# Will this change to a Trainium2 kernel pass its check?

The kernel runs 3 model parts in a row (vith, stable3, phimoe) on the 8 cores of one Trainium2 chip. It is written with Tile and Bass and kept as a source tree under src/, which a build step joins into one file. The check builds it, runs it in the instruction-level simulator with the race detector on, and compares the outputs with a reference. The source before the change passes.

## The change

~~~diff
--- a/src/common/consts.py
+++ b/src/common/consts.py
@@ -5,6 +5,7 @@
     "low": (256, (128, 128), BF, 0, 8),
     "lowT": (512, (128, 128), BF, 0, 8),
     "one_row": (768, (1, 128), BF, 0, 8),
+    "rows4": (13760, (128, 128), BF, 0, 8),
     "sel": (1024, (128, 2, 32), BF, 0, 8),
     "cols": (1152, (128, 117), BF, 0, 8),
     "colf": (1408, (128, 117), F32, 0, 8),
@@ -30,11 +31,15 @@
     dve.memset(t.eps[:, 1:2], -0.5)
     dve.memset(t.one_row[:], 1.0)
     dve.memset(t.sel[:], 0.0)
+    dve.memset(t.rows4[:], 0.0)
+    dve.memset(t.bcol[:], 0.0)
     dve.memset(t.v[:, :, :, 80:81], 1.0).then_inc(s.cst_d, 1)
 def make_sel(k):
     t, s, dve = k.t, k.s, k.dve
     dve.wait_ge(s.cst, 2)
     dve.wait_ge(s.cst_d, 1)
+    for c in range(4):
+        dve.memset(t.rows4[32 * c : 32 * c + 1, :], 1.0)
     with k.nc.allow_low_precision("sums of 0 and 1"):
         for i in range(2):
             op = dve.tensor_reduce(t.sel[:, i, i * 16 : i * 16 + 16], t.eye[:].rearrange("p (r q) -> p q r", q=16), AX.X, OP.add)
--- a/src/common/sections.py
+++ b/src/common/sections.py
@@ -2,7 +2,7 @@
     "main": (
         "eye low lowT one_row sel cols colf eps st mv rcp upper one_all zero b_qkv row_qkv hT xn w_raw w_qkv xs qk v "
         "qkT P w_o w_up w_down own b_o b_down xo got mix mT h2 h2T x1 all2 hid0 hid1 part0 part1 part2 inbox y0 n1 nT row3 "
-        "acc3 angles raw3 w3 tmp3 alln hn w_o3 gates gates_f chosen chosen_b count route pick pick_g back w_gate w_gate_b "
+        "bcol rows4 angles raw3 w3 tmp3 alln hn w_o3 gates gates_f chosen chosen_b count route pick pick_g back w_gate0 w_gate1 w_gate1b "
         "w_upm cs sn P3a0 P3a1 P3b0 P3b1 part3 y1 qkT3 qk3 v3 mix3 inbox3 mT3 rot turn w_dn_b w_dn_a h hall y1b hid_rows "
         "sg hid4 hxT yx gates_all chosen_all backs0 backs1 res inbox4 "
     ).split(),
--- a/src/common/sems.py
+++ b/src/common/sems.py
@@ -10,7 +10,7 @@
     "hn",
     "gate",
     "xo",
-    "r_mix", "r_h20", "r_h21", "r_h22", "r_h23",
+    "r_mix", "r_h20", "r_h21", "r_h22",
     "r_in0", "r_in1", "r_in2", "r_in3", "r_m",
     "r_n1", "r_n2", "r_h", "r_b", "r_res",
     "r_y00", "r_y01", "r_y10", "r_y11", "r_y20", "r_y21",
--- a/src/phimoe/experts.py
+++ b/src/phimoe/experts.py
@@ -18,13 +18,20 @@
         else:
             op = eng.tensor_scalar(k.t.hxT[:, b, :], ps, col(k, "g_p", b), col(k, "b_p", b), OP.mult, OP.add)
     return op
+def block(k, n, x, b):
+    T = k.t
+    if n == "up":
+        return T.w_upm[:, x, b]
+    if x == 0:
+        return T.w_gate0[:, b]
+    if isinstance(b, slice):
+        return T.w_gate1[:, b] if b.start < 12 else T.w_gate1b[:, b.start - 12 : b.stop - 12]
+    return T.w_gate1[:, b] if b < 12 else T.w_gate1b[:, b - 12]
 def unit_pieces(k, slot, n, blocks=range(16)):
-    T = k.t
     for b in blocks:
-        w = T.w_upm[:, b] if n == "up" else T.w_gate[:, b] if b < 14 else T.w_gate_b[:, b - 14]
         for x in range(2):
-            rows, cols = slice(64 * x, 64 * x + 64), slice(UNITS * x, UNITS * x + UNITS)
-            yield slot[rows, 0, :UNITS], T.hxT[:, b, rows], w[:, cols], b == 0, b == 15
+            rows = slice(64 * x, 64 * x + 64)
+            yield slot[rows, 0, :UNITS], k.t.hxT[:, b, rows], block(k, n, x, b), b == 0, b == 15
 def flip_units(k, slot):
     out = blocks(slot, 5, 128)
     for j, lo in enumerate((0, 128, 256, 384, 320)):
--- a/src/phimoe/load.py
+++ b/src/phimoe/load.py
@@ -1,7 +1,9 @@
 import concourse.bass as bass
 from src.common.exchange import GAIN, SENT
 from src.common.stream import load
-from src.phimoe.config import PIECES, UNITS
+from src.phimoe import experts
+from src.phimoe.config import PIECES
+from src.phimoe.plan import FIRST
 from src.vith.load import column
 def early(k):
     column(k, "g_p", k.ins["phimoe_g_m"])
@@ -12,20 +14,19 @@
 def piece(k, n, x, i, window):
     T, m = k.t, 16 // PIECES
     w = k.ins[f"phimoe_w_{n}"][x].rearrange("(p j) n -> p j n", p=128)[:, m * i : m * i + m]
-    blocks = T.w_upm[:, m * i : m * i + m] if n == "up" else T.w_gate[:, m * i : m * i + m] if i < PIECES - 1 else T.w_gate_b[:]
-    load(k, f"{n}{x}{i}", blocks[:, :, x * UNITS : x * UNITS + UNITS], w, window=window)
+    load(k, f"{n}{x}{i}", experts.block(k, n, x, slice(m * i, m * i + m)), w, window=window)
 def first(k, after_d):
     k.sp.wait_ge(k.s.d_full, after_d)
-    for n, (i, x) in enumerate((i, x) for i in range(PIECES - 1) for x in range(2)):
-        if n == 9:
-            k.sp.wait_ge(k.s.r_h23, 2 * GAIN)
-        piece(k, "gate", x, i, 16 if n < 9 else 2)
-def middle(k, after_d):
-    k.sp.wait_ge(k.s.d_free, after_d)
+    for n, name in enumerate(FIRST):
+        if n == 5:
+            k.sp.wait_ge(k.s.r_h22, GAIN)
+        piece(k, "gate", int(name[4]), int(name[5]), 16 if n < 5 else 2)
+def middle(k, after_a):
+    k.sp.wait_ge(k.s.a_free, after_a)
     k.sp.wait_ge(k.s.cb_d, 10)
     k.sp.wait_ge(k.s.r_in0, 2 * GAIN)
-    for x in range(2):
-        piece(k, "gate", x, PIECES - 1, 3)
+    for i in range(PIECES - 2, PIECES):
+        piece(k, "gate", 1, i, 3)
     for i in range(2):
         for x in range(2):
             piece(k, "up", x, i, 3)
--- a/src/phimoe/order.py
+++ b/src/phimoe/order.py
@@ -12,7 +12,7 @@
     a = experts.units(k, a, d)
     a, d = experts.down(k, a, d)
     finish.send_experts(k, a, d)
-    warm.keep_d(k, d, k.t.w_upm[:, 0, :512], 18)
+    warm.keep_d(k, d, k.t.w_upm[:, 0].rearrange("p b n -> p (b n)")[:, :512], 24)
     return a, d
 def output(k, a, d, y2):
     for i in range(2):
--- a/src/phimoe/plan.py
+++ b/src/phimoe/plan.py
@@ -13,9 +13,10 @@
     "pick": (12224, (128, 2, 128), BF, 4, 8),
     "pick_g": (12736, (128, 2, 128), BF, 4, 8),
     "back": (13248, (128, 256), BF, 4, 8),
-    "w_gate": (75776, (128, 14, 896), BF, 3, 8),
-    "w_gate_b": (100864, (128, 2, 896), BF, 4, 8),
-    "w_upm": (104448, (128, 16, 896), BF, 4, 8),
+    "w_gate0": (75776, (128, 16, 448), BF, 3, 8),
+    "w_gate1": (90112, (128, 12, 448), BF, 3, 8),
+    "w_gate1b": (100864, (128, 4, 448), BF, 4, 8),
+    "w_upm": (104448, (128, 2, 16, 448), BF, 4, 8),
     "w_dn_b": (62720, (128, 3, 2048), BF, 7, 8),
     "w_dn_a": (31744, (128, 4, 2048), BF, 8, 8),
     "h": (58624, (64, 2048), BF, 7, 7),
@@ -36,8 +37,8 @@
     "back2": (156672, (128, 256), BF, 8, 9),
 }
 EARLY = ["g_p", "b_p", "gates", "gates_all"]
-FIRST = [f"gate{x}{i}" for i in range(PIECES - 1) for x in range(2)]
-MIDDLE = [f"gate{x}{PIECES - 1}" for x in range(2)] + [f"up{x}{i}" for i in range(2) for x in range(2)]
+FIRST = [f"gate0{i}" for i in range(PIECES)] + [f"gate1{i}" for i in range(PIECES - 2)]
+MIDDLE = [f"gate1{i}" for i in range(PIECES - 2, PIECES)] + [f"up{x}{i}" for i in range(2) for x in range(2)]
 MIDDLE_B = [f"up{x}{i}" for i in range(2, PIECES) for x in range(2)]
 LATE_B = [f"dn1{j}" for j in range(3)]
 LATE_A = [f"dn0{j}" for j in range(3)] + ["dn03", "dn13"]
--- a/src/schedule.py
+++ b/src/schedule.py
@@ -7,7 +7,7 @@
 from src.vith import order as vith
 def settle(k):
     s, pool = k.s, k.pool
-    vith_sends = (s.t_mix, 1), (s.t_h2, 6), (s.t_n, 2), (s.t_p0, 2), (s.t_p1, 2), (s.t_p2, 2)
+    vith_sends = (s.t_mix, 1), (s.t_h2, 3), (s.t_n, 2), (s.t_p0, 2), (s.t_p1, 2), (s.t_p2, 2)
     other_sends = (s.t_q0, 4), (s.t_q1, 4), (s.t_h, 1), (s.t_m, 1), (s.t_y, 7), (s.t_cr, 3), (s.hello, 1)
     for sem, n in vith_sends + other_sends:
         pool.wait_ge(sem, SENT * n)
--- a/src/stable3/order.py
+++ b/src/stable3/order.py
@@ -31,9 +31,9 @@
     rows = a
     a = qkv.project(k, "v", t, a)
     qkv.rotate(k, t, rows)
-    a, d = also("v", a, d)
     qkv.project(k, "qk", u, a + 1, range(5))
     cols = qkv.columns(k, t, a)
+    d = also("columns", a, d)[1]
     if t == 0:
         warm.table(k, FN.Exp)
     a = rows = qkv.project(k, "qk", u, a + 1, range(5, 10))
@@ -42,6 +42,7 @@
     a = qkv.project(k, "v", u, a)
     if t == 2:
         phimoe_load.late(k, a)
+    a, d = also("v", a, d)
     qkv.rotate(k, u, rows)
     d = lifted = attend.lift_tile(k, t, d, scored)
     a = weighed = weights(k, t, a, lifted)
@@ -53,14 +54,14 @@
     a, d = also("mix", a, d)
     a, d = chunk(k, t, 0, a, d, flipped)
     d = lifted = attend.lift_tile(k, u, d, scored)
-    a, d = chunk(k, t, 1, a, d, flipped)
     if t == 0:
         k.act.wait_ge(k.s.t_p0, 2 * SENT)
+    a, d = chunk(k, t, 1, a, d, flipped)
     a = weighed = weights(k, u, a, lifted)
-    for c in (2, 3):
-        a, d = chunk(k, t, c, a, d, flipped)
+    a, d = chunk(k, t, 2, a, d, flipped)
     d = mixed = attend.values(k, u, d, weighed)
     a, d = also("values", a, d)
+    a, d = chunk(k, t, 3, a, d, flipped)
     a = flipped = out_proj.flip_mix(k, u, a, mixed)
     for c in range(4):
         a, d = chunk(k, u, c, a, d, flipped)
@@ -81,7 +82,7 @@
         d = vith_order.fold(k, 2, d)
         phimoe_load.late_b(k, d)
         return a, d
-    a, d = pair(k, 0, a, d, v=tokens, weights=down(0), mix=down(1), values=last)
+    a, d = pair(k, 0, a, d, columns=tokens, weights=down(0), mix=down(1), values=last)
     for u, n in ((1, 2), (0, 1)):
         vith_finish.send_rows(k, y0, u, n)
     route.send(k)
@@ -89,11 +90,11 @@
 def second(k, a, d, y1):
     rows = []
     def fold(a, d):
-        for h in range(2):
-            a = finish.fold_rows(k, 0, h, a)
-            rows.append(a)
-        finish.give_credit(k, a)
-        phimoe_finish.send_input(k, a)
+        a = finish.fold_rows(k, 0, len(rows), a)
+        rows.append(a)
+        if len(rows) == 2:
+            finish.give_credit(k, a)
+            phimoe_finish.send_input(k, a)
         return a, d
     def norm(a, d):
         phimoe_norm.root(k, 9, rows)
@@ -101,7 +102,7 @@
     def send(a, d):
         phimoe_norm.send(k, 9)
         return a, d
-    a, d = pair(k, 2, a, d, scores=fold, weights=norm, mix=send)
+    a, d = pair(k, 2, a, d, scores=fold, v=fold, weights=norm, mix=send)
     finish.send_first(k, y1, rows[1])
     return a, d
 
--- a/src/stable3/plan.py
+++ b/src/stable3/plan.py
@@ -1,7 +1,7 @@
 from src.common.types import BF, F32
 TENSORS = {
-    "row3": (9856, (1, 2, 480), BF, 2, 7),
-    "acc3": (11776, (1, 2, 480), F32, 2, 3),
+    "row3": (9856, (128, 2, 480), BF, 2, 7),
+    "bcol": (11776, (128, 20, 32), BF, 0, 2),
     "cs": (15616, (128, 4, 20), BF, 0, 7),
     "sn": (15776, (128, 4, 20), BF, 0, 7),
     "angles": (15936, (128, 2, 4, 10), BF, 0, 7),
--- a/src/stable3/qkv.py
+++ b/src/stable3/qkv.py
@@ -39,7 +39,7 @@
     if js[-1] < KT - 1:
         return n
     for u, x in enumerate(parts):
-        op = pe.matmul(slot[:, u, :320], T.one_row[:], T.row3[:, :, x * 160 : x * 160 + 160], start=False, stop=True)
+        op = pe.matmul(slot[:, u, :320], T.rows4[:], T.row3[:, :, x * 160 : x * 160 + 160], start=False, stop=True)
     op.then_inc(s.a_full, 1)
     act.wait_ge(s.cst_d, 3)
     act.wait_ge(s.a_full, n + 1)
--- a/src/stable3/weights.py
+++ b/src/stable3/weights.py
@@ -1,7 +1,6 @@
 from src.common.consts import COLS, col
 from src.common.stream import N
 from src.common.types import FN, OP
-PARTS = ((0, 8), (8, 20))
 def combine(k, j):
     s, T, act, dve = k.s, k.t, k.act, k.dve
     if j == 0:
@@ -15,24 +14,23 @@
     act.activation(tmp, T.raw3[:, :, 0, j, :], FN.Copy, scale=col(k, "g_s", j)).then_inc(s.cb_a, 1)
     dve.wait_ge(s.cb_a, j + 1)
     dve.scalar_tensor_tensor(T.w3[:, j], T.raw3[:, :, 1, j, :], col(k, "g_s", 10 + j), tmp, OP.mult, OP.add).then_inc(s.cb_d, 1)
-def bias_part(k, i, d):
-    s, T, pe, dve = k.s, k.t, k.pe, k.dve
-    ps = k.pd[d % 2]
-    lo, hi = PARTS[i]
-    if i == 0:
-        for n in ("b_s", "q0", "q1", "k0", "k1", "v0", "v1"):
-            pe.wait_ge(s.ld[N[n] % 16], 16 * (N[n] // 16 + 1))
-    pe.wait_ge(s.d_free, max(d - 1, 0))
+def bias_columns(k):
+    n = N["b_s"]
+    k.dve.wait_ge(k.s.ld[n % 16], 16 * (n // 16 + 1))
+    lo = COLS["b_s"][0]
+    k.dve.tensor_copy(k.t.bcol[:, :, 0], k.t.cols[:, lo : lo + 20])
+def bias(k, a):
+    s, T, pe, act, slot = k.s, k.t, k.pe, k.act, k.pa[a % 2]
+    pe.wait_ge(s.colf, 3)
+    for n in ("q0", "q1", "k0", "k1", "v0", "v1"):
+        pe.wait_ge(s.ld[N[n] % 16], 16 * (N[n] // 16 + 1))
+    pe.wait_ge(s.a_free, max(a - 1, 0))
     for b in range(2):
-        for n in range(lo, hi):
-            c = COLS["b_s"][0] + n
-            op = pe.matmul(ps[:1, b, :480], T.cols[:, c : c + 1], T.raw3[:, :, n // 10, n % 10, b * 160 : b * 160 + 160], start=n == lo, stop=n == hi - 1)
-    op.then_inc(s.d_full, 1)
-    dve.wait_ge(s.d_full, d + 1)
-    if i == 0:
-        dve.tensor_copy(T.acc3[:], ps[:1, :, :480]).then_inc(s.d_free, 1)
-    else:
-        dve.wait_ge(s.d_free, d)
-        dve.tensor_tensor(T.row3[:], ps[:1, :, :480], T.acc3[:], OP.add).then_inc(s.d_free, 1)
-    return d + 1
+        for n in range(20):
+            rows = slice(32 * (n % 4), 32 * (n % 4) + 32)
+            op = pe.matmul(slot[rows, b, :480], T.bcol[:, n, :], T.raw3[:, :, n // 10, n % 10, b * 160 : b * 160 + 160], start=n < 4, stop=n >= 16)
+    op.then_inc(s.a_full, 1)
+    act.wait_ge(s.a_full, a + 1)
+    act.copy(T.row3[:], slot[:, :, :480]).then_inc(s.a_free, 1)
+    return a + 1
 
--- a/src/vith/mlp.py
+++ b/src/vith/mlp.py
@@ -7,34 +7,32 @@
     return (k.t.hid0, k.t.hid1)[g % 2]
 def part(k, m):
     return ((k.t.part0[:], k.s.t_p0), (k.t.part1[:], k.s.t_p1), (k.t.part2[:], k.s.t_p2))[m % 3]
-def up(k, g, u, f, a, tiles):
+def up(k, g, u, f, a):
     s, T, pe = k.s, k.t, k.pe
-    lo, hi = tiles.start, tiles.stop
-    ps = k.pa[a % 2][:, 0, : 128 * (hi - lo)]
+    ps = k.pa[a % 2][:, 0, :256]
     if f == 0:
-        pe.wait_ge((s.r_h20, s.r_h22, s.r_h23)[g], GAIN * (1 if g == 0 else 2))
-        if g == 0 and lo:
-            pe.wait_ge(s.r_h21, GAIN)
+        pe.wait_ge((s.r_h20, s.r_h21, s.r_h22)[g], GAIN)
         pe.wait_ge(s.ld[N["w_up"] % 16], 16 * (N["w_up"] // 16 + 1))
     pe.wait_ge(s.a_free, max(a - 1, 0))
     for j in range(KT):
-        tokens = T.all2[:, 2 * u + lo : 2 * u + hi, :, j, :]
+        tokens = T.all2[:, u, :, j].rearrange("p r i q -> p i r q")
         op = pe.matmul(ps, T.w_up[:, j, f::HID], tokens, start=j == 0, stop=j == KT - 1)
     op.then_inc(s.a_full, 1)
     k.act.wait_ge(s.a_full, a + 1)
-    k.act.activation(hidden(k, g)[:, f, 128 * lo : 128 * hi], ps, FN.Gelu_apprx_tanh, bias=col(k, "b_up", f)).then_inc(s.a_free, 1)
+    k.act.activation(hidden(k, g)[:, f, :], ps, FN.Gelu_apprx_tanh, bias=col(k, "b_up", f)).then_inc(s.a_free, 1)
     return a + 1
 def down(k, g, i, a, d, after_a):
     s, T, pe = k.s, k.t, k.pe
     m = 2 * g + i
     room, sent = part(k, m)
-    pe.wait_ge(s.a_free, after_a)
     pe.wait_ge(s.ld[N["w_down"] % 16], 16 * (N["w_down"] // 16 + 1))
     for eng, free, full, n, ps, c in ((k.act, s.a_free, s.a_full, a, k.pa[a % 2], 0), (k.dve, s.d_free, s.d_full, d, k.pd[d % 2], 1)):
         pe.wait_ge(free, max(n - 1, 0))
         for h in range(2):
             lo = c * 640 + h * 320
             for f in range(HID):
+                if c == h == 0:
+                    pe.wait_ge(s.a_free, after_a - HID + 1 + f)
                 op = pe.matmul(ps[:, h, :320], hidden(k, g)[:, f, i * 128 : i * 128 + 128], T.w_down[:, f, lo : lo + 320], start=f == 0, stop=f == HID - 1)
         op.then_inc(full, 1)
         eng.wait_ge(full, n + 1)
--- a/src/vith/norm2.py
+++ b/src/vith/norm2.py
@@ -29,11 +29,11 @@
     k.act.wait_ge(s.a_full, a + 1)
     k.dve.wait_ge(s.d_full, d + 1)
     for j in range(10):
-        ps = (halves[0][:, j] if j < 4 else halves[1][:, j - 4]).rearrange("p (t q) -> p t q", t=6)
+        ps = (halves[0][:, j] if j < 4 else halves[1][:, j - 4]).rearrange("p (u i q) -> p u i q", u=3, i=2)
         if j < 4:
-            op = k.act.activation(T.h2T[:, :, j, :], ps, FN.Identity, scale=col(k, "g_m", j), bias=col(k, "b_m", j))
+            op = k.act.activation(T.h2T[:, :, j], ps, FN.Identity, scale=col(k, "g_m", j), bias=col(k, "b_m", j))
         else:
-            op = k.dve.tensor_scalar(T.h2T[:, :, j, :], ps, col(k, "g_m", j), col(k, "b_m", j), OP.mult, OP.add)
+            op = k.dve.tensor_scalar(T.h2T[:, :, j], ps, col(k, "g_m", j), col(k, "b_m", j), OP.mult, OP.add)
         if j in (3, 9):
             op.then_inc((s.a_free, s.d_free)[j == 9], 1)
     return a + 1, d + 1
@@ -41,7 +41,6 @@
     s, T = k.s, k.t
     k.pool.wait_ge(s.a_free, after_a)
     k.pool.wait_ge(s.d_free, after_d)
-    for u, recv in zip(GROUPS, ((s.r_h20, s.r_h21), (s.r_h22, s.r_h22), (s.r_h23, s.r_h23))):
-        for i in range(2):
-            push(k, T.all2[:, 2 * u + i], T.h2T[:, 2 * u + i], recv[i], s.t_h2, repeat="R p j q -> S p R j q")
+    for u, recv in zip(GROUPS, (s.r_h20, s.r_h21, s.r_h22)):
+        push(k, T.all2[:, u], T.h2T[:, u], recv, s.t_h2, repeat="R p j i q -> S p R j i q")
 
--- a/src/vith/order.py
+++ b/src/vith/order.py
@@ -73,6 +73,7 @@
     first = d = attend.lift_half(k, 0, 1, d, d - 1)
     d = attend.row_max(k, 1, 3, d, a)
     prep.to_float(k, 20, 45, N["b_down"], 2)
+    weights.bias_columns(k)
     prep.to_float(k, 45, 117, N["b_p"], 3)
     for j in range(3):
         a = attend.weights(k, 0, j, a, first)
@@ -107,43 +108,42 @@
         last = norm2.half(k, 6, c, d)
     phimoe_load.first(k, d)
     norm2.rows(k, 6, last)
-    norm2.add_bias(k, 6)
-    d = weights.bias_part(k, 0, d)
+    a = weights.bias(k, a)
     a, d = norm2.columns(k, 6, a, d)
     norm2.send(k, a, d)
+    norm2.add_bias(k, 6)
+    warm.keep_d(k, d, k.t.raw3[:, 0, 0].rearrange("p j c -> p (j c)")[:, :512], 14)
     warm.table(k, FN.Gelu_apprx_tanh)
-    d = weights.bias_part(k, 1, d)
     return a, d
 def fold(k, g, d):
     d = finish.fold_group(k, g, d)
     finish.give_credit(k, g, d)
     return d
 def mlp_groups(k, a, d):
-    for tiles in (range(0, 1), range(1, 2)):
-        for f in range(HID):
-            a = mlp.up(k, 0, GROUPS[0], f, a, tiles)
+    for f in range(HID):
+        a = mlp.up(k, 0, GROUPS[0], f, a)
     for j in range(7, 10):
         weights.combine(k, j)
-    phimoe_load.middle(k, d)
+    phimoe_load.middle(k, a)
     held = a
     for i in range(2):
         a, d = mlp.down(k, 0, i, a, d, held)
         mlp.send(k, 0, i, a, d)
     for f in range(HID):
-        a = mlp.up(k, 1, GROUPS[1], f, a, range(2))
-        if f == 3:
-            d = fold(k, 0, d)
-            finish.norm_group(k, 7, 0, d)
+        a = mlp.up(k, 1, GROUPS[1], f, a)
     held = a
     for i in range(2):
         a, d = mlp.down(k, 1, i, a, d, held)
         if i == 0:
-            d = finish.flip_group(k, 7, 0, d)
+            d = fold(k, 0, d)
+            finish.norm_group(k, 7, 0, d)
         mlp.send(k, 1, i, a, d)
     route.choose(k, d)
     for f in range(HID):
-        a = mlp.up(k, 2, GROUPS[2], f, a, range(2))
+        a = mlp.up(k, 2, GROUPS[2], f, a)
         if f == 1:
+            d = finish.flip_group(k, 7, 0, d)
+        if f == 2:
             d = route.places(k, d)
     stable3_load.late(k, a)
     phimoe_load.middle_b(k)
--- a/src/vith/plan.py
+++ b/src/vith/plan.py
@@ -22,9 +22,9 @@
     "mix": (170496, (128, 6, 160), BF, 1, 2),
     "mT": (172416, (128, 10, 96), BF, 2, 2),
     "h2": (174336, (96, 1280), BF, 2, 2),
-    "h2T": (176896, (128, 6, 10, 16), BF, 2, 4),
+    "h2T": (176896, (128, 3, 10, 2, 16), BF, 2, 4),
     "x1": (178816, (96, 1280), F32, 2, 6),
-    "all2": (16384, (128, 6, 8, 10, 16), BF, 2, 4),
+    "all2": (16384, (128, 3, 8, 10, 2, 16), BF, 2, 4),
     "hid0": (50944, (128, 5, 256), BF, 3, 5),
     "hid1": (53504, (128, 5, 256), BF, 3, 4),
     "part0": (56064, (128, 1280), BF, 3, 4),
~~~

## Review

The change moves the bias sum to a_full slots, splits w_gate, reshapes all2 and drops r_h23. This look asks where tiles are placed in src/vith/plan.py and what their lifetimes are.

~~~text
$ cat -n src/vith/plan.py | sed -n '1,70p'
1	from src.common.types import BF, F32
2	TENSORS = {
3	    "b_qkv": (2848, (1, 3, 160), BF, 0, 0),
4	    "row_qkv": (3808, (1, 3, 160), BF, 0, 0),
5	    "hT": (16384, (128, 10, 768), BF, 0, 0),
6	    "xn": (31744, (128, 2, 1280), BF, 0, 0),
7	    "w_raw": (44544, (128, 3, 10, 160), BF, 0, 0),
8	    "w_qkv": (54144, (128, 3, 10, 160), BF, 0, 0),
9	    "xs": (190336, (128, 6, 1280), BF, 0, 0),
10	    "qk": (36864, (128, 6, 4, 128), BF, 0, 1),
11	    "v": (63744, (128, 6, 2, 81), BF, 0, 1),
12	    "qkT": (65696, (128, 4, 768), BF, 0, 1),
13	    "P": (16384, (128, 2, 6, 768), BF, 1, 1),
14	    "w_o": (75776, (128, 10, 1280), BF, 0, 2),
15	    "w_up": (139776, (128, 10, 640), BF, 0, 4),
16	    "w_down": (152576, (128, 5, 1280), BF, 0, 5),
17	    "own": (165376, (96, 1280), BF, 0, 2),
18	    "b_o": (205696, (96, 1280), BF, 0, 2),
19	    "b_down": (208256, (96, 1280), BF, 0, 3),
20	    "xo": (190336, (96, 1280), F32, 1, 2),
21	    "got": (167936, (96, 8, 160), BF, 1, 2),
22	    "mix": (170496, (128, 6, 160), BF, 1, 2),
23	    "mT": (172416, (128, 10, 96), BF, 2, 2),
24	    "h2": (174336, (96, 1280), BF, 2, 2),
25	    "h2T": (176896, (128, 6, 10, 16), BF, 2, 4),
26	    "x1": (178816, (96, 1280), F32, 2, 6),
27	    "all2": (16384, (128, 6, 8, 10, 16), BF, 2, 4),
28	    "hid0": (50944, (128, 5, 256), BF, 3, 5),
29	    "hid1": (53504, (128, 5, 256), BF, 3, 4),
30	    "part0": (56064, (128, 1280), BF, 3, 4),
31	    "part1": (58624, (128, 1280), BF, 3, 6),
32	    "part2": (61184, (128, 1280), BF, 3, 6),
33	    "inbox": (64256, (128, 2, 2, 1280), BF, 3, 6),
34	    "y0": (183936, (96, 1280), BF, 3, 8),
35	    "n1": (186496, (96, 1280), BF, 3, 5),
36	    "nT": (189056, (128, 2, 10, 32), BF, 3, 6),
37	}
38	FIRST = ["x0", "x1", "g_a", "b_a", "w_k", "w_v", "b_k", "b_v", "x2", "x3", "x4", "x5", "b_q", "w_q"]
39	SECOND = [f"own{t}" for t in range(6)] + ["g_m", "b_m", "b_up", "b_o", "b_down"]
40	W_O = ["w_o0", "w_o1"]
41	THIRD = ["w_up", "w_down"]
~~~

src/vith/plan.py gives offsets, shapes and a pair of numbers per tile, likely the first and last phase. Addresses: all2 is 7680 elements of BF per partition (15360 bytes) at 16384, w_o at 75776. This look asks how the stable3 tiles, row3, raw3 and w3, are placed and until when.

~~~text
$ cat -n src/stable3/plan.py | sed -n '1,60p'
1	from src.common.types import BF, F32
2	TENSORS = {
3	    "row3": (9856, (1, 2, 480), BF, 2, 7),
4	    "acc3": (11776, (1, 2, 480), F32, 2, 3),
5	    "cs": (15616, (128, 4, 20), BF, 0, 7),
6	    "sn": (15776, (128, 4, 20), BF, 0, 7),
7	    "angles": (15936, (128, 2, 4, 10), BF, 0, 7),
8	    "raw3": (101376, (128, 3, 2, 10, 320), BF, 0, 3),
9	    "w3": (31744, (128, 10, 3, 320), BF, 2, 7),
10	    "tmp3": (195456, (128, 2, 960), F32, 2, 3),
11	    "alln": (190336, (128, 2, 8, 10, 32), BF, 4, 6),
12	    "hn": (200576, (128, 10, 512), BF, 4, 7),
13	    "w_o3": (16384, (128, 3, 2560), BF, 5, 7),
14	    "P3a0": (53504, (128, 2, 384), BF, 5, 7),
15	    "P3a1": (55040, (128, 2, 384), BF, 5, 7),
16	    "P3b0": (56576, (128, 2, 512), BF, 5, 7),
17	    "P3b1": (186496, (128, 2, 512), BF, 6, 7),
18	    "qkT3": (133120, (128, 8, 512), BF, 5, 7),
19	    "qk3": (141312, (128, 4, 8, 128), BF, 5, 7),
20	    "v3": (149504, (128, 4, 4, 81), BF, 5, 7),
21	    "part3": (152576, (128, 2, 2560), BF, 6, 7),
22	    "y1": (178816, (96, 2560), BF, 7, 9),
23	    "y1b": (20480, (96, 2560), BF, 8, 8),
24	    "mix3": (4768, (128, 4, 384), BF, 4, 7),
25	    "inbox3": (165376, (128, 2, 2560), BF, 5, 8),
26	    "mT3": (175616, (128, 2, 3, 128), BF, 5, 7),
27	    "rot": (210816, (128, 2, 8, 20), F32, 5, 7),
28	    "turn": (2848, (128, 2, 8, 20), F32, 5, 7),
29	}
30	SMALL = ["g_s", "b_s", "cos", "sin"]
31	EARLY = ["q0", "q1", "k0", "k1", "v0", "v1"]
32	LATE = ["w_o30", "w_o31", "w_o32"]
~~~

This look asks what src/phimoe/plan.py places in the low bytes and around 62720 to 110000 before the change.

~~~text
$ cat -n src/phimoe/plan.py | sed -n '1,60p'
1	from concourse import mybir
2	from src.common.types import BF, F32
3	from src.phimoe.config import PIECES
4	TENSORS = {
5	    "gates": (8352, (128, 2, 2), BF, 0, 8),
6	    "gates_all": (8896, (128, 2, 16), BF, 0, 8),
7	    "chosen_all": (8960, (128, 2, 16), BF, 4, 8),
8	    "gates_f": (11808, (128, 4), F32, 4, 8),
9	    "chosen": (11840, (128, 4), F32, 4, 8),
10	    "chosen_b": (11872, (128, 4), BF, 4, 8),
11	    "count": (11904, (128, 1), mybir.dt.int32, 4, 8),
12	    "route": (11936, (128, 72), F32, 4, 8),
13	    "pick": (12224, (128, 2, 128), BF, 4, 8),
14	    "pick_g": (12736, (128, 2, 128), BF, 4, 8),
15	    "back": (13248, (128, 256), BF, 4, 8),
16	    "w_gate": (75776, (128, 14, 896), BF, 3, 8),
17	    "w_gate_b": (100864, (128, 2, 896), BF, 4, 8),
18	    "w_upm": (104448, (128, 16, 896), BF, 4, 8),
19	    "w_dn_b": (62720, (128, 3, 2048), BF, 7, 8),
20	    "w_dn_a": (31744, (128, 4, 2048), BF, 8, 8),
21	    "h": (58624, (64, 2048), BF, 7, 7),
22	    "hall": (190336, (128, 2, 2048), BF, 7, 8),
23	    "hid_rows": (4768, (128, 512), BF, 8, 8),
24	    "sg": (48128, (128, 448), F32, 8, 8),
25	    "hid4": (29696, (128, 4, 128), BF, 8, 8),
26	    "hxT": (25600, (128, 16, 128), BF, 8, 8),
27	    "yx": (165376, (128, 2048), BF, 9, 9),
28	    "backs0": (50944, (128, 8, 128), BF, 6, 9),
29	    "backs1": (162816, (128, 8, 128), BF, 6, 9),
30	    "inbox4": (200576, (128, 8, 256), BF, 8, 9),
31	    "res": (198528, (128, 2, 256), BF, 7, 9),
32	    "y2": (199552, (128, 2, 256), BF, 8, 9),
33	    "part4": (143360, (128, 2, 2048), BF, 8, 9),
34	    "yx2": (151552, (128, 2048), BF, 8, 9),
35	    "extra": (155648, (128, 2, 256), BF, 8, 9),
36	    "back2": (156672, (128, 256), BF, 8, 9),
37	}
38	EARLY = ["g_p", "b_p", "gates", "gates_all"]
39	FIRST = [f"gate{x}{i}" for i in range(PIECES - 1) for x in range(2)]
40	MIDDLE = [f"gate{x}{PIECES - 1}" for x in range(2)] + [f"up{x}{i}" for i in range(2) for x in range(2)]
41	MIDDLE_B = [f"up{x}{i}" for i in range(2, PIECES) for x in range(2)]
42	LATE_B = [f"dn1{j}" for j in range(3)]
43	LATE_A = [f"dn0{j}" for j in range(3)] + ["dn03", "dn13"]
~~~

This look asks which low bytes src/common/consts.py holds and in what order the constants and sel are built.

~~~text
$ cat -n src/common/consts.py | sed -n '1,70p'
1	from src.common.types import AX, BF, EPS, F32, NEG, OP
2	COLS = {"g_a": (0, 10), "b_a": (10, 10), "g_m": (20, 10), "b_m": (30, 10), "b_up": (40, 5), "g_s": (45, 20), "b_s": (65, 20), "g_p": (85, 16), "b_p": (101, 16)}
3	TENSORS = {
4	    "eye": (0, (128, 128), BF, 0, 8),
5	    "low": (256, (128, 128), BF, 0, 8),
6	    "lowT": (512, (128, 128), BF, 0, 8),
7	    "one_row": (768, (1, 128), BF, 0, 8),
8	    "sel": (1024, (128, 2, 32), BF, 0, 8),
9	    "cols": (1152, (128, 117), BF, 0, 8),
10	    "colf": (1408, (128, 117), F32, 0, 8),
11	    "eps": (1888, (128, 2), F32, 0, 8),
12	    "st": (1920, (128, 3, 4, 6), F32, 0, 8),
13	    "mv": (2208, (128, 3, 8), F32, 0, 8),
14	    "rcp": (2304, (128, 2, 8), F32, 0, 8),
15	    "upper": (7840, (128, 128), BF, 0, 8),
16	    "one_all": (8096, (128, 128), BF, 0, 8),
17	    "zero": (8384, (128, 128), F32, 0, 0),
18	}
19	def make(k):
20	    t, s, dve, pool = k.t, k.s, k.dve, k.pool
21	    pool.memset(t.zero[:], 0.0).then_inc(s.cst, 1)
22	    pool.wait_ge(s.cst, 1)
23	    pool.affine_select(t.eye[:], t.zero[:], pattern=[[-1, 128]], compare_op=OP.not_equal, fill=1.0, base=0, channel_multiplier=1).then_inc(s.cst, 1)
24	    pool.affine_select(t.low[:], t.zero[:], pattern=[[-1, 128]], compare_op=OP.is_ge, fill=NEG, base=0, channel_multiplier=1)
25	    pool.affine_select(t.lowT[:], t.zero[:], pattern=[[1, 128]], compare_op=OP.is_ge, fill=NEG, base=0, channel_multiplier=-1)
26	    pool.memset(t.qk[:], 1.0).then_inc(s.cst, 1)
27	    pool.affine_select(t.upper[:], t.zero[:], pattern=[[-1, 128]], compare_op=OP.is_ge, fill=1.0, base=0, channel_multiplier=1)
28	    pool.memset(t.one_all[:], 1.0).then_inc(s.cst, 1)
29	    dve.memset(t.eps[:, 0:1], EPS)
30	    dve.memset(t.eps[:, 1:2], -0.5)
31	    dve.memset(t.one_row[:], 1.0)
32	    dve.memset(t.sel[:], 0.0)
33	    dve.memset(t.v[:, :, :, 80:81], 1.0).then_inc(s.cst_d, 1)
34	def make_sel(k):
35	    t, s, dve = k.t, k.s, k.dve
36	    dve.wait_ge(s.cst, 2)
37	    dve.wait_ge(s.cst_d, 1)
38	    with k.nc.allow_low_precision("sums of 0 and 1"):
39	        for i in range(2):
40	            op = dve.tensor_reduce(t.sel[:, i, i * 16 : i * 16 + 16], t.eye[:].rearrange("p (r q) -> p q r", q=16), AX.X, OP.add)
41	    op.then_inc(s.cst_d, 1)
42	def col(k, name, j, rows=slice(0, 128)):
43	    return k.t.colf[rows, COLS[name][0] + j : COLS[name][0] + j + 1]
~~~

Offsets now: bcol spans 11776 to 13056 where acc3 was; rows4 spans 13760 to 14016, just after back; w_gate1b spans 100864 to 104448 over raw3 at 101376. Hazards to check: lifetimes, r_h22 on SP, a_free counts, PSUM contents, bcol ordering. This look asks in what order src/vith/order.py issues bias_part, norm2.columns, the up groups and the loads, from the end of attention to the third group.

~~~text
$ cat -n src/vith/order.py | sed -n '81,160p'
81	    d = attend.lift_half(k, 1, 0, d, d - 1)
82	    a = attend.weights(k, 0, 3, a, first)
83	    second = d = attend.lift_half(k, 1, 1, d, d - 1)
84	    for j in range(4, 6):
85	        a = attend.weights(k, 0, j, a, first)
86	    held = a
87	    for j in range(6):
88	        a = attend.weights(k, 1, j, a, second)
89	        if j < 3:
90	            d = attend.values(k, 0, (2 * j, 2 * j + 1), d, held)
91	        elif j == 3:
92	            d = attend.values(k, 1, (0, 1, 2), d, a - 1)
93	        else:
94	            d = attend.values(k, 1, (j - 1,), d, a - 1)
95	    d = attend.values(k, 1, (5,), d, a)
96	    return a, d
97	def owner(k, a, d):
98	    out_proj.send_mix(k, d)
99	    for j in range(2):
100	        weights.combine(k, j)
101	    a, d = out_proj.flip_mix(k, a, d)
102	    after = a, d
103	    for j in range(2, 7):
104	        weights.combine(k, j)
105	    for c in range(2):
106	        d = out_proj.project(k, c, d, *after)
107	        last = norm2.half(k, 6, c, d)
108	    phimoe_load.first(k, d)
109	    norm2.rows(k, 6, last)
110	    norm2.add_bias(k, 6)
111	    d = weights.bias_part(k, 0, d)
112	    a, d = norm2.columns(k, 6, a, d)
113	    norm2.send(k, a, d)
114	    warm.table(k, FN.Gelu_apprx_tanh)
115	    d = weights.bias_part(k, 1, d)
116	    return a, d
117	def fold(k, g, d):
118	    d = finish.fold_group(k, g, d)
119	    finish.give_credit(k, g, d)
120	    return d
121	def mlp_groups(k, a, d):
122	    for tiles in (range(0, 1), range(1, 2)):
123	        for f in range(HID):
124	            a = mlp.up(k, 0, GROUPS[0], f, a, tiles)
125	    for j in range(7, 10):
126	        weights.combine(k, j)
127	    phimoe_load.middle(k, d)
128	    held = a
129	    for i in range(2):
130	        a, d = mlp.down(k, 0, i, a, d, held)
131	        mlp.send(k, 0, i, a, d)
132	    for f in range(HID):
133	        a = mlp.up(k, 1, GROUPS[1], f, a, range(2))
134	        if f == 3:
135	            d = fold(k, 0, d)
136	            finish.norm_group(k, 7, 0, d)
137	    held = a
138	    for i in range(2):
139	        a, d = mlp.down(k, 1, i, a, d, held)
140	        if i == 0:
141	            d = finish.flip_group(k, 7, 0, d)
142	        mlp.send(k, 1, i, a, d)
143	    route.choose(k, d)
144	    for f in range(HID):
145	        a = mlp.up(k, 2, GROUPS[2], f, a, range(2))
146	        if f == 1:
147	            d = route.places(k, d)
148	    stable3_load.late(k, a)
149	    phimoe_load.middle_b(k)
150	    qkv3.order_tokens(k, 0)
151	    qkv3.prepare(k, a)
152	    d = fold(k, 1, d)
153	    finish.norm_group(k, 8, 1, d)
154	    d = route.first_pass(k, d)
155	    return a, d
~~~

The plan lines are known; this look asks how src/common/stream.py numbers the loads in N, applies windows and issues them.

~~~text
$ cat -n src/common/stream.py | sed -n '1,70p'
1	from src.phimoe import plan as phimoe
2	from src.stable3 import plan as stable3
3	from src.vith import plan as vith
4	ORDER = vith.FIRST + vith.SECOND + stable3.SMALL + phimoe.EARLY + vith.W_O + stable3.EARLY + vith.THIRD
5	ORDER += phimoe.FIRST + phimoe.MIDDLE + stable3.LATE + phimoe.MIDDLE_B + phimoe.LATE_B + phimoe.LATE_A
6	N = {name: n for n, name in enumerate(ORDER)}
7	def load(k, name, dst, src, window=16, **how):
8	    n = N[name]
9	    if n >= window:
10	        k.sp.wait_ge(k.s.ld[(n - window) % 16], 16 * ((n - window) // 16 + 1))
11	    k.sp.dma_start(out=dst, in_=src, **how).then_inc(k.s.ld[n % 16], 16)
~~~

The old loads of w_gate are known from the diff. This look asks for all of src/phimoe/load.py, its waits and later loads.

~~~text
$ cat -n src/phimoe/load.py | sed -n '1,75p'
1	import concourse.bass as bass
2	from src.common.exchange import GAIN, SENT
3	from src.common.stream import load
4	from src.phimoe.config import PIECES, UNITS
5	from src.vith.load import column
6	def early(k):
7	    column(k, "g_p", k.ins["phimoe_g_m"])
8	    column(k, "b_p", k.ins["phimoe_b_m"])
9	    gates = k.ins["phimoe_gates"].rearrange("(i p) x -> p i x", p=128)
10	    load(k, "gates", k.t.gates[:], gates[:, :, bass.ds(k.pid * 2, 2)])
11	    load(k, "gates_all", k.t.gates_all[:], gates)
12	def piece(k, n, x, i, window):
13	    T, m = k.t, 16 // PIECES
14	    w = k.ins[f"phimoe_w_{n}"][x].rearrange("(p j) n -> p j n", p=128)[:, m * i : m * i + m]
15	    blocks = T.w_upm[:, m * i : m * i + m] if n == "up" else T.w_gate[:, m * i : m * i + m] if i < PIECES - 1 else T.w_gate_b[:]
16	    load(k, f"{n}{x}{i}", blocks[:, :, x * UNITS : x * UNITS + UNITS], w, window=window)
17	def first(k, after_d):
18	    k.sp.wait_ge(k.s.d_full, after_d)
19	    for n, (i, x) in enumerate((i, x) for i in range(PIECES - 1) for x in range(2)):
20	        if n == 9:
21	            k.sp.wait_ge(k.s.r_h23, 2 * GAIN)
22	        piece(k, "gate", x, i, 16 if n < 9 else 2)
23	def middle(k, after_d):
24	    k.sp.wait_ge(k.s.d_free, after_d)
25	    k.sp.wait_ge(k.s.cb_d, 10)
26	    k.sp.wait_ge(k.s.r_in0, 2 * GAIN)
27	    for x in range(2):
28	        piece(k, "gate", x, PIECES - 1, 3)
29	    for i in range(2):
30	        for x in range(2):
31	            piece(k, "up", x, i, 3)
32	def middle_b(k):
33	    k.sp.wait_ge(k.s.r_n2, GAIN)
34	    for i in range(2, PIECES):
35	        for x in range(2):
36	            piece(k, "up", x, i, 3)
37	def late_b(k, after_d):
38	    t, w = k.t, k.ins["phimoe_w_down"]
39	    for sem in (k.s.t_p1, k.s.t_p2):
40	        k.sp.wait_ge(sem, 2 * SENT)
41	    k.sp.wait_ge(k.s.d_full, after_d)
42	    for j in range(3):
43	        load(k, f"dn1{j}", t.w_dn_b[:, j], w[1, j * 128 : j * 128 + 128, :], window=4)
44	def late(k, after_a):
45	    t, w = k.t, k.ins["phimoe_w_down"]
46	    k.sp.wait_ge(k.s.a_full, after_a)
47	    for j in range(3):
48	        load(k, f"dn0{j}", t.w_dn_a[:, j], w[0, j * 128 : j * 128 + 128, :], window=4)
49	    for x in range(2):
50	        load(k, f"dn{x}3", t.w_dn_a[64 * x : 64 * x + 64, 3], w[x, 384:, :], window=4)
~~~

New hazard: gate05 is load 48, window 2, sharing a semaphore with gates_all, load 32. The diff also adds a keep_d call with count 14 and raises the count of another from 18 to 24. This look asks which PSUM slot src/common/warm.py writes and after which waits.

~~~text
$ cat -n src/common/warm.py | sed -n '1,50p'
1	def start(k, count):
2	    k.pe.wait_ge(k.s.cst, 2)
3	    k.pe.wait_ge(k.s.cst_d, 1)
4	    for _ in range(count):
5	        k.pe.matmul(k.pd[1][:, 0, :128], k.t.eye[:], k.t.eye[:], start=True, stop=True)
6	def keep_d(k, d, data, count):
7	    k.pe.wait_ge(k.s.d_free, max(d - 1, 0))
8	    for _ in range(count):
9	        k.pe.matmul(k.pd[d % 2][:, 0, :], k.t.eye[:], data, start=True, stop=True)
10	def table(k, fn):
11	    k.act.activation(k.t.mv[:, 0, 7:8], k.t.eps[:, 0:1], fn)
~~~

warm.keep_d writes pd[d % 2]. The diff moves add_bias after send and reshapes h2T. This look asks for the whole of src/vith/norm2.py with its waits.

~~~text
$ cat -n src/vith/norm2.py | sed -n '1,55p'
1	from src.common import norm
2	from src.common.consts import col
3	from src.common.exchange import push
4	from src.common.flip import blocks, flip
5	from src.common.stream import N
6	from src.common.types import FN, OP
7	from src.vith.config import GROUPS
8	ROWS = slice(0, 96)
9	def half(k, n, c, after_d):
10	    k.dve.wait_ge(k.s.d_free, after_d)
11	    return norm.part(k, n, k.t.x1[:], ROWS, 1280, range(2 * c, 2 * c + 2))
12	def rows(k, n, last):
13	    norm.root(k, n, ROWS, last)
14	    norm.center(k, n, k.t.x1[:], ROWS, k.t.h2[:])
15	def add_bias(k, n):
16	    s, T, pool = k.s, k.t, k.pool
17	    pool.wait_ge(s.ld[N["b_down"] % 16], 16 * (N["b_down"] // 16 + 1))
18	    pool.wait_ge(s.n_xn, n + 1)
19	    pool.tensor_tensor(T.x1[:], T.x1[:], T.b_down[:], OP.add).then_inc(s.xo, 1)
20	def columns(k, n, a, d):
21	    s, T, pe = k.s, k.t, k.pe
22	    pe.wait_ge(s.n_xn, n + 1)
23	    halves = blocks(k.pa[a % 2], 4, 96), blocks(k.pd[d % 2], 6, 96)
24	    pe.wait_ge(s.a_free, max(a - 1, 0))
25	    flip(k, halves[0], T.h2[:], ROWS, range(4), 10).then_inc(s.a_full, 1)
26	    pe.wait_ge(s.d_free, max(d - 1, 0))
27	    flip(k, halves[1], T.h2[:], ROWS, range(4, 10), 10).then_inc(s.d_full, 1)
28	    k.act.wait_ge(s.colf, 2)
29	    k.act.wait_ge(s.a_full, a + 1)
30	    k.dve.wait_ge(s.d_full, d + 1)
31	    for j in range(10):
32	        ps = (halves[0][:, j] if j < 4 else halves[1][:, j - 4]).rearrange("p (t q) -> p t q", t=6)
33	        if j < 4:
34	            op = k.act.activation(T.h2T[:, :, j, :], ps, FN.Identity, scale=col(k, "g_m", j), bias=col(k, "b_m", j))
35	        else:
36	            op = k.dve.tensor_scalar(T.h2T[:, :, j, :], ps, col(k, "g_m", j), col(k, "b_m", j), OP.mult, OP.add)
37	        if j in (3, 9):
38	            op.then_inc((s.a_free, s.d_free)[j == 9], 1)
39	    return a + 1, d + 1
40	def send(k, after_a, after_d):
41	    s, T = k.s, k.t
42	    k.pool.wait_ge(s.a_free, after_a)
43	    k.pool.wait_ge(s.d_free, after_d)
44	    for u, recv in zip(GROUPS, ((s.r_h20, s.r_h21), (s.r_h22, s.r_h22), (s.r_h23, s.r_h23))):
45	        for i in range(2):
46	            push(k, T.all2[:, 2 * u + i], T.h2T[:, 2 * u + i], recv[i], s.t_h2, repeat="R p j q -> S p R j q")
~~~

The diff changes the wait inside mlp.down. This look asks for the sends and credits of src/vith/mlp.py.

~~~text
$ cat -n src/vith/mlp.py | sed -n '1,75p'
1	from src.common.consts import col
2	from src.common.exchange import GAIN, SENT, scatter_tile
3	from src.common.stream import N
4	from src.common.types import FN
5	from src.vith.config import HID, KT
6	def hidden(k, g):
7	    return (k.t.hid0, k.t.hid1)[g % 2]
8	def part(k, m):
9	    return ((k.t.part0[:], k.s.t_p0), (k.t.part1[:], k.s.t_p1), (k.t.part2[:], k.s.t_p2))[m % 3]
10	def up(k, g, u, f, a, tiles):
11	    s, T, pe = k.s, k.t, k.pe
12	    lo, hi = tiles.start, tiles.stop
13	    ps = k.pa[a % 2][:, 0, : 128 * (hi - lo)]
14	    if f == 0:
15	        pe.wait_ge((s.r_h20, s.r_h22, s.r_h23)[g], GAIN * (1 if g == 0 else 2))
16	        if g == 0 and lo:
17	            pe.wait_ge(s.r_h21, GAIN)
18	        pe.wait_ge(s.ld[N["w_up"] % 16], 16 * (N["w_up"] // 16 + 1))
19	    pe.wait_ge(s.a_free, max(a - 1, 0))
20	    for j in range(KT):
21	        tokens = T.all2[:, 2 * u + lo : 2 * u + hi, :, j, :]
22	        op = pe.matmul(ps, T.w_up[:, j, f::HID], tokens, start=j == 0, stop=j == KT - 1)
23	    op.then_inc(s.a_full, 1)
24	    k.act.wait_ge(s.a_full, a + 1)
25	    k.act.activation(hidden(k, g)[:, f, 128 * lo : 128 * hi], ps, FN.Gelu_apprx_tanh, bias=col(k, "b_up", f)).then_inc(s.a_free, 1)
26	    return a + 1
27	def down(k, g, i, a, d, after_a):
28	    s, T, pe = k.s, k.t, k.pe
29	    m = 2 * g + i
30	    room, sent = part(k, m)
31	    pe.wait_ge(s.a_free, after_a)
32	    pe.wait_ge(s.ld[N["w_down"] % 16], 16 * (N["w_down"] // 16 + 1))
33	    for eng, free, full, n, ps, c in ((k.act, s.a_free, s.a_full, a, k.pa[a % 2], 0), (k.dve, s.d_free, s.d_full, d, k.pd[d % 2], 1)):
34	        pe.wait_ge(free, max(n - 1, 0))
35	        for h in range(2):
36	            lo = c * 640 + h * 320
37	            for f in range(HID):
38	                op = pe.matmul(ps[:, h, :320], hidden(k, g)[:, f, i * 128 : i * 128 + 128], T.w_down[:, f, lo : lo + 320], start=f == 0, stop=f == HID - 1)
39	        op.then_inc(full, 1)
40	        eng.wait_ge(full, n + 1)
41	        if m >= 3:
42	            eng.wait_ge(sent, SENT * (m // 3))
43	        out = room[:, c * 640 : c * 640 + 640].rearrange("p (h n) -> p h n", h=2)
44	        (eng.copy if eng is k.act else eng.tensor_copy)(out, ps[:, :, :320]).then_inc(free, 1)
45	    return a + 1, d + 1
46	def send(k, g, i, after_a, after_d):
47	    s = k.s
48	    room, sent = part(k, 2 * g + i)
49	    if g == 2 and i == 0:
50	        k.pool.wait_ge(s.cr0, GAIN)
51	    k.pool.wait_ge(s.a_free, after_a)
52	    k.pool.wait_ge(s.d_free, after_d)
53	    scatter_tile(k, k.t.inbox[:, 1 - g % 2, i], room, (s.r_in0, s.r_in1)[g % 2], sent)
~~~

cr0 guards the third group's send. bias_columns sits between the to_float calls for b_down and b_p. This look asks which engine src/vith/prep.py uses for to_float and what it increments.

~~~text
$ cat -n src/vith/prep.py | sed -n '1,60p'
1	from src.common.consts import COLS, col
2	from src.common.stream import N
3	from src.common.types import FN, OP
4	PARTS = {"q": slice(0, 1), "kv": slice(1, 3)}
5	def to_float(k, lo, hi, last, count):
6	    for i in range(max(last - 15, 0), last + 1):
7	        k.dve.wait_ge(k.s.ld[i % 16], 16 * (i // 16 + 1))
8	    k.dve.tensor_copy(k.t.colf[:, lo:hi], k.t.cols[:, lo:hi]).then_inc(k.s.colf, 1)
9	def scale_weights(k, eng, part, js, sem):
10	    for n in part:
11	        eng.wait_ge(k.s.ld[N[f"w_{n}"] % 16], 16 * (N[f"w_{n}"] // 16 + 1))
12	    eng.wait_ge(k.s.colf, 1)
13	    for j in js:
14	        out, raw = (x[:, PARTS[part], j] for x in (k.t.w_qkv, k.t.w_raw))
15	        if eng is k.act:
16	            op = eng.activation(out, raw, FN.Copy, scale=col(k, "g_a", j))
17	        else:
18	            op = eng.tensor_scalar(out, raw, col(k, "g_a", j), None, OP.mult)
19	    op.then_inc(sem, 1)
20	def bias_row(k, part, d):
21	    s, t, pe = k.s, k.t, k.pe
22	    out = k.pd[d % 2][:1, 0, : 160 * len(part)]
23	    for n in ("b_a", *(f"w_{n}" for n in part)):
24	        pe.wait_ge(s.ld[N[n] % 16], 16 * (N[n] // 16 + 1))
25	    pe.wait_ge(s.d_free, max(d - 1, 0))
26	    for j in range(10):
27	        op = pe.matmul(out, t.cols[:, COLS["b_a"][0] + j : COLS["b_a"][0] + j + 1], t.w_raw[:, PARTS[part], j], start=j == 0, stop=j == 9)
28	    op.then_inc(s.d_full, 1)
29	    return d + 1
30	def bias_row_out(k, part, d):
31	    s, dve = k.s, k.dve
32	    for n in part:
33	        dve.wait_ge(s.ld[N[f"b_{n}"] % 16], 16 * (N[f"b_{n}"] // 16 + 1))
34	    dve.wait_ge(s.d_full, d + 1)
35	    out, b = (x[:, PARTS[part]].rearrange("p s n -> p (s n)") for x in (k.t.row_qkv, k.t.b_qkv))
36	    dve.tensor_tensor(out, k.pd[d % 2][:1, 0, : 160 * len(part)], b, OP.add).then_inc(s.d_free, 1)
~~~

prep.to_float is on DVE with colf. The diff and src/vith/norm2.py show that push fills r_h20, r_h21 and r_h22. This look asks what src/common/exchange.py adds per push and how credits work.

~~~text
$ cat -n src/common/exchange.py | sed -n '1,75p'
1	from src.common.types import ALL
2	GAIN = 16
3	PAIR_GAIN = 32
4	SENT = 16
5	def hello(k):
6	    k.pool.remote_sem_update_broadcast(k.s.hello, k.s.t_cr, bir_kernel_barrier=ALL)
7	def push(k, dst, src, recv, sent, **pattern):
8	    k.pool.remote_dma_broadcast_einops(dst, src, recv, sent, **pattern)
9	def scatter_tile(k, inbox, part, recv, sent):
10	    push(k, inbox, part, recv, sent, rearrange="R (S p) n -> S (R p) n")
11	def credit(k, sem):
12	    k.pool.remote_sem_update_broadcast(sem, k.s.t_cr)
~~~

What does the check print for the changed kernel?

## Verdict

1. Memory: bcol (11776 to 13056) lies in old acc3, before the phase 4 tiles; rows4 starts where back ends, 13760. w_gate1b (100864 to 104448) overlaps raw3, but middle waits a_free after the first ups, behind the PE reads of bias and keep_d, and cb_d 10.
2. Bias: DVE zeroes bcol before cst_d 1, copies b_s before colf 3, and PE waits for colf 3. Four strips start at n<4; rows4 sums rows 0, 32, 64, 96. Rounding of four BF parts is likely harmless.
3. all2 and h2T: one push per group gives GAIN; settle expects 3. Token order i, r, q is kept.
4. mlp.down waits per f up to after_a before its first bank ends. Fold 0 and its credit stay ahead of the third group's wait on cr0.
5. Heaviest risk: load 48 (gate05, window 2) shares ld[0] with gates_all, load 32; SP waits for 46, not 32. Old load 59 reused the semaphore of 43 with SP waits on 56 and none on 43, and passed, so queue order likely covers it. This stays open but weighs less.

Forecast: passes.

## The check

~~~text
tile_stack_vith_stable3_phimoe.py: 45 modules, 1669 lines
Relative error of output 0 in the simulator: 3.509e-03
Relative error of output 1 in the simulator: 5.019e-03
Relative error of output 2 in the simulator: 6.047e-03
1 passed
~~~

## What the pass rests on

The check passed with relative errors of 3.5e-03 to 6.0e-03, so no listed hazard fired. What does the check print when the new per-f wait of mlp.down comes one activation too early?

For i = 0, the changed mlp.down no longer waits for a_free at after_a before its first matmul; it waits per f up to after_a. That last wait, at f = 4, guards the hidden tile column written by the last gelu on ACT. With the count lowered by one, in the first down (i = 0) of group 0 or 1, where a equals after_a, the PE wait for a_free at max(a - 1, 0) adds nothing, so PE reads hidden(k, g)[:, 4] without an order after ACT's write. The race detector should report a data race between the ACT activation and the PE matmul on hid0.

~~~diff
--- a/src/vith/mlp.py
+++ b/src/vith/mlp.py
@@ -32,7 +32,7 @@
             lo = c * 640 + h * 320
             for f in range(HID):
                 if c == h == 0:
-                    pe.wait_ge(s.a_free, after_a - HID + 1 + f)
+                    pe.wait_ge(s.a_free, after_a - HID + f)
                 op = pe.matmul(ps[:, h, :320], hidden(k, g)[:, f, i * 128 : i * 128 + 128], T.w_down[:, f, lo : lo + 320], start=f == 0, stop=f == HID - 1)
         op.then_inc(full, 1)
         eng.wait_ge(full, n + 1)
~~~

The check should fail with RaceCondition between the write of hid0 by the gelu in src/vith/mlp.py up and the matmul read in down; an uninitialized read of hid0 is the less likely form.

~~~text
tile_stack_vith_stable3_phimoe.py: 45 modules, 1669 lines
E   concourse.bass_interp.WorkerRaceCondition: Worker process crashed during simulation: 1 (exit code 1), 2 (exit code 1), 3 (exit code 1), 4 (exit code 1), 5 (exit code 1), 6 (exit code 1), 7 (exit code 1), 8 (exit code 1)
E   Worker 1 raised bass_rust.RaceCondition: Single-core race (core 0)
E   READ(timed_kernel/hid0_134) without proper synchronization with prior op WRITE(timed_kernel/hid0_134) which is Activation instruction #78, but this READ is only synchronized with Activation instructions through #77.
E   Prior Instruction I-1529 : ACT Activation wait:S[a_full]>=50 out=[dt.bfloat16@timed_kernel/hid0_134_set+1024:[[1280, 128], [1, 256]]] in=[dt.float32@pa1_set:[[1024, 128], [1, 256]], dt.float32@timed_kernel/colf_101_set+44:[[117, 128], [1, 1]], 1, 0] func=ActivationFunctionType.Gelu_apprx_tanh  update:S[a_free]++1 layer=timed_kernel
E   Current Instruction I-1568 :  PE Matmult wait:S[a_free]>=49 out=[dt.float32@pa0_set:[[1024, 128], [1, 320]]] in=[dt.bfloat16@timed_kernel/w_down_122_set+5120:[[6400, 128], [1, 320]], dt.bfloat16@timed_kernel/hid0_134_set+1024:[[1280, 128], [1, 128]]] start_tensor_calc=False stop_tensor_calc=True tile_size=(128, 128) tile_position=(0, 0)  layer=timed_kernel
E   Prior WRITE AP: PhysicalAccessPattern(ap=[[1280, 128], [1, 256]], offset=1024, dtype=dt.bfloat16, dynamic_ap_info=None, memref='timed_kernel/hid0_134', memsetref='timed_kernel/hid0_134_set', shape_register=None, bass_ap=None)
E   Current READ AP: PhysicalAccessPattern(ap=[[1280, 128], [1, 128]], offset=1024, dtype=dt.bfloat16, dynamic_ap_info=None, memref='timed_kernel/hid0_134', memsetref='timed_kernel/hid0_134_set', shape_register=None, bass_ap=None)
E   Shadow view of prior WRITE:879
E   Shadow view of current READ:883
E   Prior Instruction Traceback:
E     File "test_sim_stack_vith_stable3_phimoe.py", line 1161, in test_tile_stack_vith_stable3_phimoe
E       _rtest()
E     File "test_sim_stack_vith_stable3_phimoe.py", line 867, in test_tile_stack_vith_stable3_phimoe
E       _ret = tile_stack_vith_stable3_phimoe_kernel(tc, ins, outs)
E     File "src/main.py:13, in tile_stack_vith_stable3_phimoe_kernel
E       schedule__run(common_kernel__open_kernel(tc, ins, outs))
E     File "src/schedule.py:29, in schedule__run
E       a, d = vith_order__mlp_groups(k, a, d)
E     File "src/vith/order.py:124, in vith_order__mlp_groups
E       a = vith_mlp__up(k, 0, vith_config__GROUPS[0], f, a)
E     File "src/vith/mlp.py:22, in vith_mlp__up
E       k.act.activation(vith_mlp__hidden(k, g)[:, f, :], ps, common_types__FN.Gelu_apprx_tanh, bias=common_consts__col(k, "b_up", f)).then_inc(s.a_free, 1)
E   Current Instruction Traceback:
E     File "test_sim_stack_vith_stable3_phimoe.py", line 1161, in test_tile_stack_vith_stable3_phimoe
E       _rtest()
E     File "test_sim_stack_vith_stable3_phimoe.py", line 867, in test_tile_stack_vith_stable3_phimoe
E       _ret = tile_stack_vith_stable3_phimoe_kernel(tc, ins, outs)
E     File "src/main.py:13, in tile_stack_vith_stable3_phimoe_kernel
E       schedule__run(common_kernel__open_kernel(tc, ins, outs))
E     File "src/schedule.py:29, in schedule__run
E       a, d = vith_order__mlp_groups(k, a, d)
E     File "src/vith/order.py:130, in vith_order__mlp_groups
E       a, d = vith_mlp__down(k, 0, i, a, d, held)
E     File "src/vith/mlp.py:36, in vith_mlp__down
E       op = pe.matmul(ps[:, h, :320], vith_mlp__hidden(k, g)[:, f, i * 128 : i * 128 + 128], T.w_down[:, f, lo : lo + 320], start=f == 0, stop=f == vith_config__HID - 1)
E   caused by RuntimeError: in instruction I-1568: OpDebugInfo(OpDebugInfoData { op_name: None, tensorizer_id: None, filename: Some("tile_stack_vith_stable3_phimoe.py"), lineno: Some(1048), bass_funcname: Some("vith_mlp__down"), kernel_name: Some("test_tile_stack_vith_stable3_phimoe:timed_kernel"), 
E   (The other workers' errors are in this exception's `raised`, and on stderr.)
1 failed
~~~

## Why

In src/vith/mlp.py, the changed down drops its opening wait for a_free at after_a. Instead, in the first half of the ACT part, PE waits for after_a - HID + 1 + f before the matmul on hidden column f, so column 4 still waits for after_a. With that count lowered by one, the run ended in RaceCondition: the PE matmul waited for a_free>=49 and read hid0 at offset 1024, synchronized through Activation instruction #77, while the gelu that wrote it was #78. The bias sum, the w_gate split and the semaphore that gates_all shares with gate05 were not isolated by any run. In these runs the kernel held where PE's a_free wait ahead of reading hidden column 4 counted the gelu that wrote it, and failed where it fell one short.

Read before the verdict: src/vith/plan.py:1-70, src/stable3/plan.py:1-60, src/phimoe/plan.py:1-60, src/common/consts.py:1-70, src/vith/order.py:81-160, src/common/stream.py:1-70, src/phimoe/load.py:1-75, src/common/warm.py:1-50, src/vith/norm2.py:1-55, src/vith/mlp.py:1-75, src/vith/prep.py:1-60, src/common/exchange.py:1-75.
